# Will this change to a Trainium2 kernel pass its check?

The kernel runs 3 model parts in a row (siglip, confl, internlm) on the 8 cores of one Trainium2 chip. It is written with Tile and Bass and kept as a source tree under src/, which a build step joins into one file. The check builds it, runs it in the instruction-level simulator with the race detector on, and compares the outputs with a reference. The source before the change passes.

## The change

~~~diff
--- a/src/common/own.py
+++ b/src/common/own.py
@@ -49,4 +49,5 @@
 def launch(nc, a, s, h, k, W):
     nc.gpsimd.wait_ge(s.own_dve[h], 2 * k + 2)
     exchange.gather(nc, s, a[f"hall{h}"][:, :, 0:W], a[f"hsend{h}"][:, 0:W], s.gat[h])
+    nc.gpsimd.wait_ge(s.gat[h], ARRIVE * (k + 1))
 
--- a/src/schedule.py
+++ b/src/schedule.py
@@ -85,22 +85,19 @@
     tables.turn(nc, a, s)
     up1 = lambda h, hooks: ff.up(nc, a, s, stream, h, "f1", 10 + 4 * h, 2, C("b_f1up"), cplan.F1UP, hooks)
     down1 = lambda h, hooks: ff.down(nc, a, s, stream, h, "f1", 10 + 4 * h, (24 + 4 * h, 18 + 4 * h, 6), cplan.F1DOWN, hooks)
-    up1(0, {0: lambda: take(1), 2: lambda: go(1, 1, 0)})
+    up1(0, {0: lambda: take(1), 1: lambda: go(1, 1, 0)})
     down1(0, {0: lambda: out(1, 1)})
     nc.tensor.wait_ge(s.tab_dve, 3)
     key(0)
-    up1(1, {0: lambda: got(0, 2, "b_f1down", 0.5), 1: lambda: go(0, 2, 1), 3: lambda: out(0, 2)})
+    up1(1, {1: lambda: got(0, 2, "b_f1down", 0.5), 2: lambda: go(0, 2, 1), 3: lambda: out(0, 2)})
     down1(1, {})
     cqkv.project(nc, a, s, stream, 0, 3, (26, 6), C1, lambda: got(1, 2, "b_f1down", 0.5))
     go(1, 2, 1)
     out(1, 2)
     cqkv.rotate(nc, a, s, 0)
-    warm(nc, a, 16, 4)
     cqkv.project(nc, a, s, stream, 1, 3, (26, 6), C1)
     table(nc, a, ACT.Exp, 2)
-    warm(nc, a, 8, 4)
     cqkv.rotate(nc, a, s, 1)
-    nc.gpsimd.wait_ge(s.gat[1], 48)
     for h in range(2):
         outputs.send(nc, s, full[0], a[f"y0_{h}"][:, :], h, s.yout0)
     attn.run(nc, a, s, stream, 8, 4, (32, 26, 6), lambda h: got(h, 3, "b_o", 1.0), lambda h: go(h, 3, 2), lambda h: out(h, 3))
@@ -119,16 +116,18 @@
     iqkv.fold(nc, a, s, stream, C("ilm_g0"), 0)
     conv.taps(nc, a, s)
     iqkv.fold(nc, a, s, stream, C("ilm_g1"), 1)
-    warm(nc, a, 16, 2)
+    for c in (3, 4):
+        keys.chunk(nc, a, s, stream, c, (2, 3))
     conv.norm(nc, a, s, C1)
+    nc.tensor.wait_ge(s.kt_act, 10)
     for j, h in enumerate((1, 0)):
         conv.project(nc, a, s, stream, h, (40 + 4 * j, 30 + 2 * j, 10 + 2 * j), {})
     nc.tensor.wait_ge(s.cv_dve, 4)
-    key(3)
+    key(5)
     got(1, 4, "b_pw2", 1.0)
     go(1, 4, 3)
     out(1, 4)
-    for c in range(4, 8):
+    for c in range(6, 8):
         key(c)
     up2 = lambda j, h, hooks: ff.up(nc, a, s, stream, h, "f2", 18 + 4 * j, 5, C("b_f2up"), cplan.F2UP, hooks)
     down2 = lambda j, h, hooks: ff.down(nc, a, s, stream, h, "f2", 18 + 4 * j, (48 + 4 * j, 34 + 4 * j, 14), cplan.F2DOWN, hooks)
@@ -147,7 +146,6 @@
 def tail(nc, a, s, stream, full):
     got = lambda: chain.collect(nc, a, s, 0, 5, cplan.ROW["b_f2down"][1], 0.5, stream.at(cplan.B_F2))
     outputs.send(nc, s, full[1], a["y1_1"][:, :], 1, s.yout1)
-    warm(nc, a, 8, 1)
     iqkv.project(nc, a, s, 6, got)
     table(nc, a, ACT.Exp, 5)
     own.average(nc, a, s, 0, 5)
~~~

## Review

Nothing has been printed yet beyond the change itself, which moves a wait on s.gat, shifts hooks, drops warm calls and issues keys.chunk for chunks 3 and 4 earlier. This look asks how src/schedule.py orders these steps before the change.

~~~text
$ cat -n src/schedule.py | sed -n '1,80p'
1	from concourse import mybir
2	from src.common import consts, outputs, own, plan, vectors
3	from src.common.arena import Arena
4	from src.common.sems import Sems
5	from src.common.stream import Stream
6	from src.common.warm import table, warm
7	from src.confl import attn, chain, conv, ff, tables
8	from src.confl import plan as cplan
9	from src.confl import qkv as cqkv
10	from src.internlm import keys, mix, scores, spread
11	from src.internlm import plan as iplan
12	from src.internlm import qkv as iqkv
13	from src.siglip import entry
14	from src.siglip import layer as siglip
15	from src.siglip import plan as splan
16	ACT = mybir.ActivationFunctionType
17	BF = mybir.dt.bfloat16
18	TAIL = "junk hI it1 it2 rot vN snew qb qI sT im isum iP iPb idiag iPT hall1 ident ident32 ics iw_qkv kTc xown recv0 sel selg brow st mv tot nw tmp0 normO gsum y1_0 y1_1"
19	LAST = "vN idiag iPT v0 v1 v2 v3 mixI iw_o part0 recv0 perm y1_1 sel y2"
20	LATER = "y2 mixI y1_0 hI it1 it2 rot vN snew qb qI sT im isum iP iPb idiag iPT".split()
21	def prologue(nc, a, s, stream, ins, vs, vc, vt):
22	    splan.vectors(vs, ins)
23	    vectors.load(nc.scalar, vs, a["rowS"], s.vec_in)
24	    splan.load(nc, a, stream, ins)
25	    consts.make(nc, a, s)
26	    splan.load_rest(nc, a, stream, ins)
27	    pid = nc.sync.partition_id()
28	    cplan.load(nc, a, stream, ins, pid)
29	    cplan.vectors(vc, vt, ins, pid)
30	    iplan.vectors(vc, ins)
31	    vectors.load(nc.sync, vt, a["rowT"], s.vec_in3)
32	    vectors.load_columns(nc.sync, vc, a["colC"], s.vec_in2)
33	    iplan.keys(nc, a, stream, ins, 0)
34	    nc.tensor.wait_ge(s.con_dve, 1)
35	    ps, loaded = a.f32(7, vs.w), (s.vec_in, 16 * len(vs.loads))
36	    vectors.columns(nc, a, vs, a["rowS"], ps, loaded, s.vec_pe, slice(0, 18))
37	    nc.scalar.wait_ge(s.vec_pe, 1)
38	    nc.scalar.copy(a["biasA"][:, :], ps[:, 0:9])
39	    nc.scalar.copy(a["gainA"][:, :], ps[:, 9:18]).then_inc(s.col_act, 1)
40	    entry.residual_load(nc, a, s, ins, nc.gpsimd.partition_id())
41	    nc.tensor.wait_ge(s.col_act, 1)
42	    vectors.columns(nc, a, vs, a["rowS"], ps, loaded, s.vec_pe, slice(18, None))
43	def later_loads(nc, a, s, stream, ins):
44	    nc.sync.wait_ge(s.gat[1], 48)
45	    nc.sync.wait_ge(s.vec_pe, 3)
46	    iplan.keys(nc, a, stream, ins, 1)
47	    iplan.weights(nc, a, stream, ins)
48	    iplan.last(nc, a, stream, ins)
49	    nc.sync.wait_ge(s.dn_pe, 40)
50	    nc.sync.wait_ge(s.gat[1], 64)
51	    iplan.values(nc, a, stream, ins)
52	def blocks(nc, a, s, stream, vs, vc, vt, full):
53	    S, C = (lambda n: a["vecS"][:, vs.col[n] :]), (lambda n: a["vecC"][:, vc.col[n] :])
54	    C1 = lambda n: C(n)[:, 0:1]
55	    key = lambda c: keys.chunk(nc, a, s, stream, c, (4, 7))
56	    got = lambda h, k, row, factor: chain.collect(nc, a, s, h, k, cplan.ROW[row][1], factor, stream.at(cplan.ROW[row][0]))
57	    take = lambda h: chain.handover(nc, a, s, h, 1, 288, stream.at(splan.BD))
58	    go = lambda h, k, n: chain.settle(nc, a, s, h, k, n)
59	    out = lambda h, k: own.launch(nc, a, s, h, k, 256)
60	    def finish():
61	        vectors.keep(nc, a.f32(7, vs.w), a["vecS"][:, 0 : vs.w], (s.vec_pe, 2), s.vec_dve)
62	        for eng in (nc.scalar, nc.vector, nc.tensor):
63	            eng.wait_ge(s.vec_dve, 1)
64	    siglip.start(nc, a, s, stream, S("b_q"), finish)
65	    siglip.mixes(nc, a, s, stream)
66	    table(nc, a, ACT.Gelu_apprx_tanh, 0)
67	    sgo = lambda h: siglip.settle(nc, a, s, h)
68	    up_bias = a["vecS"][:, vs.col["b_up"] : vs.col["b_up"] + 4], S("b_up_t")
69	    siglip.up(nc, a, s, stream, 0, up_bias, {1: lambda: siglip.collect(nc, a, s, stream, 1), 2: lambda: sgo(1), 4: lambda: own.launch(nc, a, s, 1, 0, 288)})
70	    nc.tensor.wait_ge(s.at_x, 4)
71	    vectors.columns(nc, a, vt, a["rowT"], a.f32(4, 15), (s.vec_in3, 16), s.vec_pe)
72	    vectors.keep(nc, a.f32(4, 15), a["taps"][:, :], (s.vec_pe, 3), s.vec_dve)
73	    vectors.keep(nc, a["colC"][:, 0 : vc.w], a["vecC"][:, 0 : vc.w], (s.vec_in2, 16 * len(vc.loads)), s.vec_dve)
74	    for eng in (nc.scalar, nc.vector):
75	        eng.wait_ge(s.vec_dve, 3)
76	    tables.expand(nc, a, s, stream, a["taps"])
77	    siglip.down(nc, a, s, stream, 0, {})
78	    nc.tensor.wait_ge(s.vec_dve, 3)
79	    tables.norms(nc, a, s, stream)
80	    nc.vector.wait_ge(s.tab_act, 7)
~~~

The first lines of src/schedule.py show key(c) using keys.chunk with the pair (4, 7), out(h, k) using own.launch, and later_loads waiting on s.gat[1] from nc.sync at lines 44 and 50. Which steps surround the edited lines from 80 onward?

~~~text
$ cat -n src/schedule.py | sed -n '80,159p'
80	    nc.vector.wait_ge(s.tab_act, 7)
81	    siglip.up(nc, a, s, stream, 1, up_bias, {2: lambda: take(0), 4: lambda: go(0, 1, 0)})
82	    siglip.down(nc, a, s, stream, 1, {1: lambda: out(0, 1)})
83	    table(nc, a, ACT.Silu, 1)
84	    nc.tensor.wait_ge(s.tab_act, 7)
85	    tables.turn(nc, a, s)
86	    up1 = lambda h, hooks: ff.up(nc, a, s, stream, h, "f1", 10 + 4 * h, 2, C("b_f1up"), cplan.F1UP, hooks)
87	    down1 = lambda h, hooks: ff.down(nc, a, s, stream, h, "f1", 10 + 4 * h, (24 + 4 * h, 18 + 4 * h, 6), cplan.F1DOWN, hooks)
88	    up1(0, {0: lambda: take(1), 2: lambda: go(1, 1, 0)})
89	    down1(0, {0: lambda: out(1, 1)})
90	    nc.tensor.wait_ge(s.tab_dve, 3)
91	    key(0)
92	    up1(1, {0: lambda: got(0, 2, "b_f1down", 0.5), 1: lambda: go(0, 2, 1), 3: lambda: out(0, 2)})
93	    down1(1, {})
94	    cqkv.project(nc, a, s, stream, 0, 3, (26, 6), C1, lambda: got(1, 2, "b_f1down", 0.5))
95	    go(1, 2, 1)
96	    out(1, 2)
97	    cqkv.rotate(nc, a, s, 0)
98	    warm(nc, a, 16, 4)
99	    cqkv.project(nc, a, s, stream, 1, 3, (26, 6), C1)
100	    table(nc, a, ACT.Exp, 2)
101	    warm(nc, a, 8, 4)
102	    cqkv.rotate(nc, a, s, 1)
103	    nc.gpsimd.wait_ge(s.gat[1], 48)
104	    for h in range(2):
105	        outputs.send(nc, s, full[0], a[f"y0_{h}"][:, :], h, s.yout0)
106	    attn.run(nc, a, s, stream, 8, 4, (32, 26, 6), lambda h: got(h, 3, "b_o", 1.0), lambda h: go(h, 3, 2), lambda h: out(h, 3))
107	    table(nc, a, ACT.Sigmoid, 3)
108	    nc.tensor.wait_ge(s.dn_act, 30)
109	    nc.tensor.wait_ge(s.dn_dve, 10)
110	    key(1)
111	    conv.glu(nc, a, s, stream, 0, 4, C1)
112	    got(1, 3, "b_o", 1.0)
113	    go(1, 3, 2)
114	    out(1, 3)
115	    key(2)
116	    conv.glu(nc, a, s, stream, 1, 4, C1)
117	    table(nc, a, ACT.Silu, 4)
118	    nc.tensor.wait_ge(s.kt_act, 6)
119	    iqkv.fold(nc, a, s, stream, C("ilm_g0"), 0)
120	    conv.taps(nc, a, s)
121	    iqkv.fold(nc, a, s, stream, C("ilm_g1"), 1)
122	    warm(nc, a, 16, 2)
123	    conv.norm(nc, a, s, C1)
124	    for j, h in enumerate((1, 0)):
125	        conv.project(nc, a, s, stream, h, (40 + 4 * j, 30 + 2 * j, 10 + 2 * j), {})
126	    nc.tensor.wait_ge(s.cv_dve, 4)
127	    key(3)
128	    got(1, 4, "b_pw2", 1.0)
129	    go(1, 4, 3)
130	    out(1, 4)
131	    for c in range(4, 8):
132	        key(c)
133	    up2 = lambda j, h, hooks: ff.up(nc, a, s, stream, h, "f2", 18 + 4 * j, 5, C("b_f2up"), cplan.F2UP, hooks)
134	    down2 = lambda j, h, hooks: ff.down(nc, a, s, stream, h, "f2", 18 + 4 * j, (48 + 4 * j, 34 + 4 * j, 14), cplan.F2DOWN, hooks)
135	    up2(0, 1, {0: lambda: got(0, 4, "b_pw2", 1.0), 1: lambda: go(0, 4, 3), 3: lambda: out(0, 4)})
136	    down2(0, 1, {})
137	    up2(1, 0, {3: lambda: got(1, 5, "b_f2down", 0.5)})
138	    def last_norm():
139	        own.average(nc, a, s, 1, 5)
140	        chain.final(nc, a, s, 1, 5)
141	        spread.square(nc, a, s)
142	    def last_spread():
143	        spread.average(nc, a, s, 11)
144	        spread.normalize(nc, a, s)
145	    down2(1, 0, {0: last_norm, 2: last_spread, "last": lambda: spread.launch(nc, a, s)})
146	    nc.gpsimd.wait_ge(s.gat[1], 96)
147	def tail(nc, a, s, stream, full):
148	    got = lambda: chain.collect(nc, a, s, 0, 5, cplan.ROW["b_f2down"][1], 0.5, stream.at(cplan.B_F2))
149	    outputs.send(nc, s, full[1], a["y1_1"][:, :], 1, s.yout1)
150	    warm(nc, a, 8, 1)
151	    iqkv.project(nc, a, s, 6, got)
152	    table(nc, a, ACT.Exp, 5)
153	    own.average(nc, a, s, 0, 5)
154	    iqkv.rotate(nc, a, s, stream)
155	    chain.final(nc, a, s, 0, 5)
156	    nc.gpsimd.wait_ge(s.y_dve, 4)
157	    outputs.send(nc, s, full[1], a["y1_0"][:, :], 0, s.yout1)
158	    scores.cached(nc, a, s)
159	    scores.softmax(nc, a, s)
~~~

The first lines of src/schedule.py define key with pair (4, 7), while the change gives chunks 3 and 4 the pair (2, 3). What do the two numbers select in keys.chunk, and which waits does it make?

~~~text
$ cat -n src/internlm/keys.py | sed -n '1,70p'
1	from src.internlm import plan
2	GROUP = 8
3	def chunk(nc, a, s, stream, c, banks):
4	    t = nc.tensor
5	    t.wait_ge(*stream.at(plan.KEYS + c))
6	    for i in range(2):
7	        ps, n = a.b16(banks[i]), 2 * c + i
8	        if n > 1:
9	            t.wait_ge(s.kt_act, n - 1)
10	        for b in range(GROUP):
11	            x = t.transpose(ps[:, b * 128 : b * 128 + 128], a["kTc"][:, GROUP * n + b, :], a["ident"][:, :])
12	        x.then_inc(s.kt_pe, 1)
13	        nc.scalar.wait_ge(s.kt_pe, n + 1)
14	        nc.scalar.copy(a["kTc"][:, GROUP * n : GROUP * n + GROUP, :].rearrange("p b s -> p (b s)"), ps).then_inc(s.kt_act, 1)
~~~

The pair in keys.chunk (lines 7 to 14) selects PSUM banks for the transposes, with s.kt_act at n-1 guarding reuse by the same routine; no wait there covers another tenant of banks 2 and 3. What do own.launch and its neighbours wait for?

~~~text
$ cat -n src/common/own.py | sed -n '1,60p'
1	from concourse import mybir
2	from src.common import exchange
3	from src.common.exchange import ARRIVE
4	from src.common.rsqrt import rsqrt
5	ALU = mybir.AluOpType
6	BANK = 5
7	def total(nc, a, s, h, k, W, bias, *loaded):
8	    t, ps, recv, sel = nc.tensor, a.f32(BANK + h, W), a[f"recv{h}"], a["sel"]
9	    t.wait_ge(s.own_dve[h], 2 * k)
10	    for load in loaded:
11	        t.wait_ge(*load)
12	    t.matmul(ps[:, :], a["selg"][:, :], bias, start=True, stop=False, skip_group_check=True)
13	    for u in range(2):
14	        t.wait_ge(s.sct[h][u], ARRIVE * (k + 1))
15	        for g in range(4):
16	            i = t.matmul(ps[32 * g : 32 * g + 32, :], sel[:, u, :], recv[:, u, g * W : g * W + W], start=False, stop=u == 1, skip_group_check=True)
17	    i.then_inc(s.own_pe[h], 1)
18	def update(nc, a, s, h, k, W, factor=1.0):
19	    v, x = nc.vector, a["xown"][:, h, 0:W]
20	    v.wait_ge(s.own_pe[h], 2 * k + 1)
21	    v.scalar_tensor_tensor(x, a.f32(BANK + h, W), factor, x, ALU.mult, ALU.add)
22	    v.drain()
23	    rows(nc, a, s, h, W)
24	def rows(nc, a, s, h, W):
25	    v, st, mv = nc.vector, a["st"][:, h, :], a["mv"][:, h, :]
26	    v.bn_stats(st, a["xown"][:, h, 0:W])
27	    v.drain()
28	    v.bn_aggr(mv, st)
29	    v.drain()
30	    v.scalar_tensor_tensor(mv[:, 1:2], mv[:, 0:1], mv[:, 0:1], mv[:, 1:2], ALU.mult, ALU.add).then_inc(s.own_dve[h], 1)
31	def average(nc, a, s, h, k):
32	    nc.tensor.wait_ge(s.own_dve[h], 2 * k + 1)
33	    nc.tensor.matmul(a.f32(BANK + h, 2), a["gsum"][:, :], a["mv"][:, h, :], start=True, stop=True).then_inc(s.own_pe[h], 1)
34	def moments(nc, a, s, h, k, eps):
35	    v, ps, tot = nc.vector, a.f32(BANK + h, 2), a["tot"][:, h, :]
36	    v.wait_ge(s.own_pe[h], 2 * k + 2)
37	    v.tensor_scalar(tot[:, 1:2], ps[:, 1:2], eps, None, ALU.add)
38	    v.drain()
39	    v.scalar_tensor_tensor(tot[:, 2:3], ps[:, 0:1], ps[:, 0:1], tot[:, 1:2], ALU.mult, ALU.subtract)
40	    return ps[:, 0:1], rsqrt(v, tot[:, 2:3], a["nw"][:, h, :, 0:1])
41	def normalize(nc, a, s, h, k, W, eps, gain, bias):
42	    v, xn, tmp, K = nc.vector, a[f"xn{h}"][:, 0:W], a[f"tmp{h}"][:, 0:W], W // 32
43	    mean, r = moments(nc, a, s, h, k, eps)
44	    v.scalar_tensor_tensor(tmp, a["xown"][:, h, 0:W], mean, gain, ALU.subtract, ALU.mult)
45	    v.drain()
46	    v.scalar_tensor_tensor(xn, tmp, r, bias, ALU.mult, ALU.add)
47	    v.drain()
48	    v.transpose(a[f"hsend{h}"][:, 0:W].rearrange("p (c t) -> p c t", c=K), xn.rearrange("p (q c) -> p c q", c=K)).then_inc(s.own_dve[h], 1)
49	def launch(nc, a, s, h, k, W):
50	    nc.gpsimd.wait_ge(s.own_dve[h], 2 * k + 2)
51	    exchange.gather(nc, s, a[f"hall{h}"][:, :, 0:W], a[f"hsend{h}"][:, 0:W], s.gat[h])
~~~

keys.chunk line 5 waits on stream.at(plan.KEYS + c) and guards reuse of its banks with s.kt_act only. Which banks do conv.glu, conv.taps, conv.norm and conv.project use, and does anything order them against transposes into banks 2 and 3?

~~~text
$ cat -n src/confl/conv.py | sed -n '1,80p'
1	from concourse import mybir
2	from src.common import exchange, mlp, tokens
3	from src.common.exchange import ARRIVE
4	from src.common.rsqrt import rsqrt
5	from src.confl import plan
6	from src.confl.config import D, EPS, K, TAPS
7	ALU = mybir.AluOpType
8	ACT = mybir.ActivationFunctionType
9	AX = mybir.AxisListType
10	GLU = ((0, 1), (2, 3))
11	CV = (4, 7, 0, 1)
12	def glu(nc, a, s, stream, h, arrived, vec):
13	    t, hall, w = nc.tensor, a[f"hall{h}"], a["cw_pw1"]
14	    t.wait_ge(s.gat[h], ARRIVE * arrived)
15	    for i in (1, 0):
16	        t.wait_ge(*stream.at(plan.PW1U + i))
17	        for c in range(K):
18	            x = t.matmul(a.f32(GLU[h][i], 256), w[:, i, c, :], tokens.half(hall, c), start=c == 0, stop=c == K - 1)
19	        x.then_inc(s.glu_pe, 1)
20	    nc.scalar.wait_ge(s.glu_pe, 2 * h + 1)
21	    nc.scalar.activation(a["sig"][:, h, :], a.f32(GLU[h][1], 256), ACT.Sigmoid, bias=vec("b_gate")).then_inc(s.glu_act, 1)
22	    nc.vector.wait_ge(s.glu_act, h + 1)
23	    nc.vector.wait_ge(s.glu_pe, 2 * h + 2)
24	    nc.vector.scalar_tensor_tensor(a["uT"][:, 7 + 256 * h : 263 + 256 * h], a.f32(GLU[h][0], 256), vec("b_u"), a["sig"][:, h, :], ALU.add, ALU.mult).then_inc(s.glu_dve, 1)
25	def taps(nc, a, s):
26	    p, v = nc.tensor, nc.vector
27	    for t in range(4):
28	        p.wait_ge(s.glu_dve, 2 if t else 1)
29	        for j in range(TAPS):
30	            x = p.matmul(a.f32(CV[t], 128), a["uT"][:, t * 128 + j : t * 128 + j + 128], a["diag"][:, j, :], start=j == 0, stop=j == TAPS - 1)
31	        x.then_inc(s.cv_pe, 1)
32	        v.wait_ge(s.cv_pe, t + 1)
33	        v.bn_stats(a["cst"][:, t, :], a.f32(CV[t], 128))
34	        v.drain()
35	        v.bn_aggr(a["cmv"][:, t, :], a["cst"][:, t, :])
36	    mv, sq = a["cmv"], a["csq"][:, 0, :]
37	    v.drain()
38	    v.tensor_tensor(sq, mv[:, :, 0], mv[:, :, 0], ALU.mult)
39	    v.drain()
40	    v.tensor_tensor(mv[:, :, 1], mv[:, :, 1], sq, ALU.add).then_inc(s.cst_dve, 1)
41	    nc.gpsimd.wait_ge(s.cst_dve, 1)
42	    exchange.gather(nc, s, a["cstall"][:, :, :], mv[:, :, :].rearrange("p t z -> p (t z)"), s.conv)
43	def norm(nc, a, s, vec):
44	    v, tot, sq = nc.vector, a["ctot"], a["csq"][:, 0, :]
45	    v.wait_ge(s.conv, ARRIVE)
46	    v.tensor_reduce(tot[:, :, :], a["cstall"][:, :, :].rearrange("p r (t z) -> p z t r", z=2), AX.X, ALU.add)
47	    v.drain()
48	    v.tensor_scalar(tot[:, :, :], tot[:, :, :], 0.125, None, ALU.mult)
49	    v.drain()
50	    v.tensor_tensor(sq, tot[:, 0, :], tot[:, 0, :], ALU.mult)
51	    v.drain()
52	    v.scalar_tensor_tensor(tot[:, 1, :], sq, EPS, tot[:, 1, :], ALU.subtract, ALU.subtract)
53	    rs = rsqrt(v, tot[:, 1, :], a["csq"])
54	    v.drain()
55	    for t in range(4):
56	        h = t // 2
57	        v.tensor_scalar(a["cn"][:, t, :], a.f32(CV[t], 128), tot[:, 0, t : t + 1], rs[:, t : t + 1], ALU.subtract, ALU.mult).then_inc(s.cv_dve, 1)
58	        nc.tensor.wait_ge(s.cv_dve, t + 1)
59	        nc.tensor.transpose(a.b16(5 + h, 256)[:, (t % 2) * 128 : (t % 2) * 128 + 128], a["cn"][:, t, :], a["ident"][:, :]).then_inc(s.cv_tr, 1)
60	        if t % 2:
61	            nc.scalar.wait_ge(s.cv_tr, t + 1)
62	            nc.scalar.activation(a["mixT"][:, 0, h * 256 : h * 256 + 256], a.b16(5 + h, 256), ACT.Silu, bias=vec("b_dw"), scale=vec("g_dw")).then_inc(s.cv_act, 1)
63	def project(nc, a, s, stream, h, pieces, hooks):
64	    lhs = lambda m, u: a["mixT"][:, 0, h * 256 + u * 128 : h * 256 + u * 128 + 128]
65	    mlp.down(nc, a, s, h, pieces, D, lhs, [128], a["cw_pw2"], [(s.cv_act, h + 1)], stream.at(plan.PW2), True, hooks)
~~~

conv.py shows taps in banks 4, 7, 0 and 1, norm transposes in 5 and 6, and glu in 0 to 3 with PE waiting s.glu_dve at 2 in taps. Hazards named: tenants of banks 2 and 3, semaphore s.gat and a blocked gpsimd, moved hooks. The conv.py and own.py lines do not show how a gather is carried out or how s.gat is incremented. How does src/common/exchange.py issue a gather and a scatter, and what is ARRIVE?

~~~text
$ cat -n src/common/exchange.py | sed -n '1,60p'
1	ARRIVE = 16
2	def gather(nc, s, out, src, sem):
3	    return nc.gpsimd.remote_dma_broadcast_einops(out, src, remote_sem=sem, local_sem=s.sent, repeat="R p f -> S p R f")
4	def scatter(nc, s, out, src, sem):
5	    return nc.gpsimd.remote_dma_broadcast_einops(out, src, remote_sem=sem, local_sem=s.sent, rearrange="R (S i) u f -> S (R i) u f")
6	def credit(nc, s, sem, *bufs):
7	    i = nc.gpsimd.remote_sem_update_broadcast(sem, s.sent, release=list(bufs))
8	    assert i.ins.remote_sem_inc() == ARRIVE, i.ins.remote_sem_inc()
~~~

The moved hooks call chain.settle and chain.collect, and take(1), which stays at hook 0, calls chain.handover; their bodies were not shown yet. Which engines, banks, tiles and counts do these touch in src/confl/chain.py?

~~~text
$ cat -n src/confl/chain.py | sed -n '1,70p'
1	from src.common import own
2	from src.confl.config import EPS, W
3	MOVES = ((0, 0, 256, 0, 0), (1, 0, 32, 0, 256), (1, 32, 224, 1, 0), (2, 0, 64, 1, 224), (2, 64, 192, 2, 0), (3, 0, 96, 2, 192), (3, 96, 160, 3, 0))
4	def collect(nc, a, s, h, k, row, factor, *loaded):
5	    own.total(nc, a, s, h, k, W, a["brow"][:, row, 0:W], *loaded)
6	    own.update(nc, a, s, h, k, W, factor)
7	def handover(nc, a, s, h, k, Ws, *loaded):
8	    v, t, x, y, ps = nc.vector, nc.tensor, a["xown"][:, h, :], a[f"y0_{h}"], a.f32(own.BANK + h, Ws)
9	    own.total(nc, a, s, h, k, Ws, a["brow"][:, 1, 0:Ws], *loaded)
10	    v.wait_ge(s.own_pe[h], 2 * k + 1)
11	    v.tensor_tensor(y[:, :], ps, x[:, 0:Ws], own.ALU.add).then_inc(s.y_dve, 1)
12	    t.wait_ge(s.y_dve, h + 1)
13	    for g, lo, n, src, first in MOVES:
14	        i = t.matmul(ps[32 * g : 32 * g + 32, lo : lo + n], a["ident"][:, 32 * src : 32 * src + 32], y[:, first : first + n], start=True, stop=True, skip_group_check=True)
15	    i.then_inc(s.hand_pe, 1)
16	    v.wait_ge(s.hand_pe, h + 1)
17	    v.tensor_copy(x[:, 0:W], ps[:, 0:W])
18	    v.drain()
19	    own.rows(nc, a, s, h, W)
20	def norm(a, n):
21	    return (a["normL"][:, 2 * n, :], a["normL"][:, 2 * n + 1, :]) if n < 4 else (a["normO"][:, 0, :], a["normO"][:, 1, :])
22	def settle(nc, a, s, h, k, n):
23	    own.average(nc, a, s, h, k)
24	    own.normalize(nc, a, s, h, k, W, EPS, *norm(a, n))
25	def final(nc, a, s, h, k):
26	    v, x, tmp, (gain, bias) = nc.vector, a["xown"][:, h, 0:W], a[f"tmp{h}"][:, 0:W], norm(a, 4)
27	    mean, r = own.moments(nc, a, s, h, k, EPS)
28	    v.scalar_tensor_tensor(tmp, x, mean, gain, own.ALU.subtract, own.ALU.mult)
29	    v.drain()
30	    v.scalar_tensor_tensor(a[f"y1_{h}"][:, :], tmp, r, bias, own.ALU.mult, own.ALU.add).then_inc(s.y_dve, 1)
~~~

The src/schedule.py lines pass hooks into ff.up and ff.down but do not show where they run. Where in src/confl/ff.py does each hook number fall, and which banks do its matmuls use?

~~~text
$ cat -n src/confl/ff.py | sed -n '1,60p'
1	from concourse import mybir
2	from src.common import mlp
3	from src.confl.config import D, FF, K
4	ACT = mybir.ActivationFunctionType
5	def up(nc, a, s, stream, h, f, n, arrived, bias, load, hooks):
6	    cols = a[f"cw_{f}up"][:, :, :].rearrange("p c (q m) -> p c m q", m=len(FF))
7	    mlp.up(nc, a, s, h, n, K, lambda c, m: cols[:, c, m, :], FF, ACT.Silu, lambda m: bias[:, m : m + 1], arrived, stream.at(load), hooks)
8	def down(nc, a, s, stream, h, f, n, pieces, load, hooks):
9	    lhs = lambda m, u: a[f"hid{h}"][:, m, u * 128 : u * 128 + 128]
10	    ready = [(s.up_act, n + m + 1) for m in range(len(FF))]
11	    mlp.down(nc, a, s, h, pieces, D, lhs, FF, a[f"cw_{f}down"], ready, stream.at(load), False, hooks)
~~~

conv.project calls mlp.down at conv.py line 65, whose banks were not shown. Which banks, semaphores and hooks does src/common/mlp.py use, so that its meeting with key chunks in banks 2 and 3 can be judged?

~~~text
$ cat -n src/common/mlp.py | sed -n '1,70p'
1	from concourse import mybir
2	from src.common import exchange, tokens
3	from src.common.exchange import ARRIVE
4	ACT = mybir.ActivationFunctionType
5	def up(nc, a, s, h, n, K, w, sizes, func, bias, arrived, loaded, hooks):
6	    t, hall, hid = nc.tensor, a[f"hall{h}"], a[f"hid{h}"]
7	    t.wait_ge(s.gat[h], ARRIVE * arrived)
8	    t.wait_ge(*loaded)
9	    for m, rows in enumerate(sizes):
10	        ps = a.f32((n + m) % 2, 256)
11	        if n + m > 1:
12	            t.wait_ge(s.up_act, n + m - 1)
13	        for c in range(K):
14	            i = t.matmul(ps[0:rows, :], w(c, m), tokens.half(hall, c), start=c == 0, stop=c == K - 1)
15	        i.then_inc(s.up_pe, 1)
16	        nc.scalar.wait_ge(s.up_pe, n + m + 1)
17	        nc.scalar.activation(hid[0:rows, m, :], ps[0:rows, :], func, bias=bias(m)[0:rows, 0:1]).then_inc(s.up_act, 1)
18	        hooks.get(m, lambda: None)()
19	def pieces(D):
20	    return [(u, lo, min(512, D - lo)) for u in range(2) for lo in range(0, D, 512)]
21	def down(nc, a, s, h, n, D, lhs, sizes, w, ready, loaded, both, hooks, only=range(6)):
22	    t, part, count = nc.tensor, a[f"part{h}"], len(pieces(D)) // 2
23	    t.wait_ge(*loaded)
24	    t.wait_ge(s.dn_act, n[1])
25	    t.wait_ge(s.dn_dve, n[2])
26	    for q, (u, lo, cols) in enumerate(pieces(D)):
27	        if q not in only:
28	            continue
29	        ps, dve = a.f32(2 + q % 2, cols), both and q % 2
30	        if q > 1:
31	            t.wait_ge(*((s.dn_dve, n[2] + q // 2) if dve else (s.dn_act, n[1] + (q // 2 if both else q - 1))))
32	        for m, rows in enumerate(sizes):
33	            if q == 0 or (u == 1 and lo == 0):
34	                t.wait_ge(*ready[m] if q == 0 else ready[-1])
35	            i = t.matmul(ps, lhs(m, u), w[0:rows, m, lo : lo + cols], start=m == 0, stop=m == len(sizes) - 1)
36	        i.then_inc(s.dn_pe, 1)
37	        eng = nc.vector if dve else nc.scalar
38	        eng.wait_ge(s.dn_pe, n[0] + q + 1)
39	        out = part[:, u, lo : lo + cols]
40	        (eng.tensor_copy(out, ps) if dve else eng.copy(out, ps)).then_inc(s.dn_dve if dve else s.dn_act, 1)
41	        hooks.get(q, lambda: None)()
42	        if q % count == count - 1:
43	            u and hooks.get("last", lambda: None)()
44	            nc.gpsimd.wait_ge(s.dn_act, n[1] + (q // 2 if both else q) + 1)
45	            nc.gpsimd.wait_ge(s.dn_dve, n[2] + ((q + 1) // 2 if both else 0))
46	            exchange.scatter(nc, s, a[f"recv{h}"][:, u : u + 1, 0:D], part[:, u : u + 1, 0:D], s.sct[h][u])
~~~

The mlp.py lines place down in banks 2 and 3 with up in 0 and 1. The change keeps launches inside attn.run. Where in src/confl/attn.py do its launches stand?

~~~text
$ cat -n src/confl/attn.py | sed -n '1,80p'
1	from src.common import attention, mlp
2	from src.confl import plan
3	from src.confl.config import D, DH
4	def run(nc, a, s, stream, n, outs, pieces, collect, settle, launch):
5	    nc.tensor.wait_ge(s.rot_dve, 8)
6	    nc.tensor.wait_ge(s.rot_act, 4)
7	    rows = lambda hd: slice(64 * hd, 64 * hd + 64)
8	    q = lambda hd, t: a["qT"][rows(hd), 0, t * 128 : t * 128 + 128]
9	    k = lambda hd: a["kT"][rows(hd), 0, :]
10	    v = lambda c, hd: a["V"][:, c, hd * DH : hd * DH + DH]
11	    mix = lambda hd, h: a["mixT"][rows(hd), 0, h * 256 : h * 256 + 256]
12	    piece = lambda q: lambda: project(nc, a, s, stream, 0, outs, pieces, {}, range(2 * q, 2 * q + 2))
13	    attention.run(nc, a, s, n, q, k, v, mix, lambda hd: 0.0, DH, 64, {5: piece(0), 6: piece(1), 8: lambda: collect(0)})
14	    rest = tuple(x + y for x, y in zip(pieces, (4, 2, 2)))
15	    project(nc, a, s, stream, 1, outs, rest, {0: lambda: settle(0), "last": lambda: launch(0)})
16	def project(nc, a, s, stream, h, outs, pieces, hooks, only=range(4)):
17	    lhs = lambda m, u: a["mixT"][:, 0, h * 256 + u * 128 : h * 256 + u * 128 + 128]
18	    mlp.down(nc, a, s, h, pieces, D, lhs, [128], a["cw_o"], [(s.at_x, outs + 2 * h + 2)], stream.at(plan.WO), True, hooks, only)
~~~

own.launch also serves the siglip part, through hooks. Which gpsimd waits, credits and scatters stand around these launches in src/siglip/layer.py, and could the added wait on s.gat block one of them?

~~~text
$ cat -n src/siglip/layer.py | sed -n '1,75p'
1	from concourse import mybir
2	from src.common import attention, exchange, mlp, own, vectors
3	from src.siglip import entry, plan, qkv
4	from src.siglip.config import D, DH, EPS, FF, K, W
5	ACT = mybir.ActivationFunctionType
6	def start(nc, a, s, stream, rows, finish):
7	    qkv.fold(nc, a, s, stream)
8	    for pair in range(2):
9	        for j in range(2):
10	            entry.statistics(nc, a, 2 * pair + j, stream.at(plan.X0 + 2 * pair + j))
11	        entry.normalize(nc, a, s, pair)
12	        if pair == 0:
13	            qkv.scale(nc, a, s, 0)
14	        for j in range(2):
15	            entry.turn(nc, a, s, 2 * pair + j)
16	            entry.keep(nc, a, s, 2 * pair + j)
17	        if pair == 0:
18	            qkv.scale_k(nc, a, s)
19	            finish()
20	            qkv.biases(nc, a, s, rows)
21	        else:
22	            qkv.scale(nc, a, s, 2)
23	        qkv.keys(nc, a, s, pair)
24	    qkv.keep(nc, a, s)
25	    qkv.values(nc, a, s)
26	    entry.residual(nc, a, s)
27	def mixes(nc, a, s, stream):
28	    q = lambda hd, t: a["qT"][0:DH, hd, t * 128 : t * 128 + 128]
29	    k = lambda hd: a["kT"][0:DH, hd, :]
30	    v = lambda c, hd: a["V"][:, c, hd * DH : hd * DH + DH]
31	    mix = lambda hd, h: a["mixT"][0:DH, hd, h * 256 : h * 256 + 256]
32	    bias = lambda hd: a["qkvb"][0:DH, 4 + hd : 5 + hd]
33	    for sem in (s.qk_dve, s.qk_act, s.v_act, s.v_dve):
34	        nc.tensor.wait_ge(sem, 2)
35	    nc.gpsimd.wait_ge(s.v_pe, 4)
36	    exchange.credit(nc, s, s.free, *(a[n][:] for n in ("recv0", "recv1", "hall0", "hall1")))
37	    nc.gpsimd.wait_ge(s.free, exchange.ARRIVE)
38	    nc.vector.wait_ge(s.res_act, 2)
39	    nc.tensor.wait_ge(s.res_act, 2)
40	    vectors.spread(nc, a, (4, 7), a["brow"][:, 2:4, :], a["normS"], (stream.at(plan.GM), stream.at(plan.BM)), (s.tab_pe, 0), (s.tab_act, 0))
41	    nc.tensor.wait_ge(s.tab_act, 2)
42	    nc.vector.wait_ge(s.tab_act, 2)
43	    piece = lambda q: lambda: project(nc, a, s, stream, 0, {}, range(2 * q, 2 * q + 2))
44	    hooks = {5: piece(0), 6: piece(1), 7: piece(2), 8: lambda: collect(nc, a, s, stream, 0)}
45	    attention.run(nc, a, s, 0, q, k, v, mix, bias, DH, 0, hooks)
46	    project(nc, a, s, stream, 1, {0: lambda: settle(nc, a, s, 0), "last": lambda: own.launch(nc, a, s, 0, 0, W)})
47	def project(nc, a, s, stream, h, hooks, only=range(6)):
48	    lhs = lambda m, u: a["mixT"][0:DH, m, h * 256 + u * 128 : h * 256 + u * 128 + 128]
49	    ready = [(s.at_x, 2 * h + 1), (s.at_x, 2 * h + 2)]
50	    mlp.down(nc, a, s, h, (6 * h, 3 * h, 3 * h), D, lhs, [DH, DH], a["sw_o"], ready, stream.at(plan.WO), True, hooks, only)
51	def settle(nc, a, s, h):
52	    own.average(nc, a, s, h, 0)
53	    own.normalize(nc, a, s, h, 0, W, EPS, a["normS"][:, 0, :], a["normS"][:, 1, :])
54	def up(nc, a, s, stream, h, bias, hooks):
55	    cols = a["sw_up"][:, :, 0:512].rearrange("p c (q m) -> p c m q", m=4)
56	    w = lambda c, m: cols[:, c, m, :] if m < 4 else a["sw_up"][:, c, 512:538]
57	    mlp.up(nc, a, s, h, 5 * h, K, w, FF, ACT.Gelu_apprx_tanh, lambda m: bias[0][:, m : m + 1] if m < 4 else bias[1][:, 0:1], 1, stream.at(plan.UP), hooks)
58	def down(nc, a, s, stream, h, hooks):
59	    lhs = lambda m, u: a[f"hid{h}"][0 : FF[m], m, u * 128 : u * 128 + 128]
60	    ready = [(s.up_act, 5 * h + m + 1) for m in range(5)]
61	    nc.tensor.wait_ge(*stream.at(plan.DOWN_T))
62	    mlp.down(nc, a, s, h, (12 + 6 * h, 6 + 6 * h, 6), D, lhs, FF, a["sw_down"], ready, stream.at(plan.DOWN), False, hooks)
63	def collect(nc, a, s, stream, h):
64	    own.total(nc, a, s, h, 0, W, a["brow"][:, 0, 0:W], stream.at(plan.BO))
65	    own.update(nc, a, s, h, 0, W)
~~~

The layer.py, attn.py and mlp.py lines place the launches in layer.py line 46 and attn.py line 15 after the same half's scatters. No named hazard stays open on the lines read; vectors.py and Tile's Rust parts were not read. Does the changed kernel run as these lines suggest?

## Verdict

1. The change makes own.launch wait for its own gather on gpsimd, shifts hooks, drops four warms and moves key chunks 3 and 4 to banks 2 and 3 before conv.norm.
2. Blocked gpsimd: each launch follows the same half's scatters (attn.py 12-15, layer.py 43-46, mlp.py 41-46), so a gather needs nothing behind the new wait. The wait removed at schedule.py 103 (48) equals 16 x (2 + 1) in launch(1, 2), line 96.
3. Semaphore s.gat: the next gather on a half needs this core's next scatter (own.py 14), which gpsimd issues after the wait. No foreign increment can meet it.
4. Banks 2 and 3, the weightiest risk: glu(1) fills both (conv.py 10). DVE waits s.glu_act at 2 before raising s.glu_dve, and PE waits s.glu_dve at 2 in taps (line 28), ahead of chunk 3. The last copies raise s.kt_act to 10; PE waits for 10 before conv.project, whose mlp.down reuses both banks. Chunk 5 waits s.kt_act at 9, and s.cv_dve at 4 frees banks 4 and 7.
5. Hooks: bank 5 + h is apart from up's 0 and 1; handover still precedes settle, collect precedes settle, settle precedes launch.
6. The kernel likely passes.

Forecast: passes.

## The check

~~~text
tile_stack_siglip_confl_internlm.py: 37 modules, 1341 lines
Relative error of output 0 in the simulator: 3.627e-03
Relative error of output 1 in the simulator: 4.877e-03
Relative error of output 2 in the simulator: 6.304e-03
1 passed
~~~

## What the pass rests on

The changed kernel passed, with relative errors of 3.627e-03, 4.877e-03 and 6.304e-03, so the traced ordering held in this run. The pair (2, 3) for chunks 3 and 4 keeps them off the banks of conv.taps. Does the check fail when those chunks use banks 4 and 7 instead?

The bank pair (2, 3) keeps the transposes of chunks 3 and 4 off banks 4 and 7, where conv.taps leaves its first two results (CV, conv.py line 11) until conv.norm reads them on DVE (line 57). keys.chunk waits for its load and for s.kt_act, and neither is raised by DVE. With banks 4 and 7 no wait in the lines read orders PE's transposes against DVE's reads in taps and norm, so a data race on bank 4 or 7 should be reported.

~~~diff
--- a/src/schedule.py
+++ b/src/schedule.py
@@ -117,7 +117,7 @@
     conv.taps(nc, a, s)
     iqkv.fold(nc, a, s, stream, C("ilm_g1"), 1)
     for c in (3, 4):
-        keys.chunk(nc, a, s, stream, c, (2, 3))
+        keys.chunk(nc, a, s, stream, c, (4, 7))
     conv.norm(nc, a, s, C1)
     nc.tensor.wait_ge(s.kt_act, 10)
     for j, h in enumerate((1, 0)):
~~~

The race detector likely raises a RaceCondition on bank 4 or bank 7, between a PE transpose of keys.chunk and a DVE read in conv.taps line 33 or conv.norm line 57.

~~~text
tile_stack_siglip_confl_internlm.py: 37 modules, 1341 lines
E   concourse.bass_interp.WorkerRaceCondition: Worker process crashed during simulation: 1 (exit code 1), 2 (exit code 1), 3 (exit code 1), 4 (exit code 1), 5 (exit code 1), 6 (exit code 1), 7 (exit code 1), 8 (exit code 1)
E   Worker 1 raised bass_rust.PsumBankConflict: PSUM bank conflict (core 0): PE WRITE(bank4) and the earlier DVE READ(bank4) both use PSUM bank 4, partitions 0-31, and nothing orders them: the earlier instruction is DVE instruction #312 and engine PE is only synchronized with DVE instructions through #303. Two engines may not access one 2048-byte PSUM bank within the same 32-partition quadrant at the same time, reads included and whether or not their bytes overlap (here partitions 0-127 on DVE and 0-127 on PE): the bank is one single-ported RAM per partition and the hardware does not arbitrate. On trn2 the NEFF runs to completion and NRT reports TRAINIUM_NC_ERROR_TYPE_PSUM_COLLISION (NRT_EXEC_COMPLETED_WITH_ERR, code 1004), a colliding read can return corrupted data and a colliding Activation or DVE write is mostly dropped; measured for every pairing of a PE write, an Activation read or write and a DVE read or write in one block, clean across quadrants and across banks. Order the two with a semaphore wait, or put them on different banks. (neuron-cc's scheduler fences such pairs, in a
E   Prior Instruction I-2570 : DVE BNStats wait:S[cv_pe]>=1 out=[dt.float32@timed_kernel/cst_163_set:[[24, 128], [1, 6]]] in=[dt.float32@bank4_set:[[512, 128], [1, 128]]]  layer=timed_kernel
E   Current Instruction I-2652 :  PE Matmult wait:S[kt_act]>=5 out=[dt.bfloat16@bank4_set:[[1024, 128], [1, 128]]] in=[dt.bfloat16@timed_kernel/ident_94_set:[[128, 128], [1, 128]], dt.bfloat16@timed_kernel/kTc_204_set+6144:[[16384, 128], [1, 128]]] start_tensor_calc=True stop_tensor_calc=True is_transpose=True tile_size=(128, 128) tile_position=(0, 0)  layer=timed_kernel
E   Prior READ AP: PhysicalAccessPattern(ap=[[512, 128], [1, 128]], offset=0, dtype=dt.float32, dynamic_ap_info=None, memref='bank4', memsetref='bank4_set', shape_register=None, bass_ap=None)
E   Current WRITE AP: PhysicalAccessPattern(ap=[[1024, 128], [1, 128]], offset=0, dtype=dt.bfloat16, dynamic_ap_info=None, memref='bank4', memsetref='bank4_set', shape_register=None, bass_ap=None)
E   Prior Instruction Traceback:
E     File "test_sim_stack_siglip_confl_internlm.py", line 1161, in test_tile_stack_siglip_confl_internlm
E       _rtest()
E     File "test_sim_stack_siglip_confl_internlm.py", line 867, in test_tile_stack_siglip_confl_internlm
E       _ret = tile_stack_siglip_confl_internlm_kernel(tc, ins, outs)
E     File "src/main.py:6, in tile_stack_siglip_confl_internlm_kernel
E       schedule__run(tc, ins, outs)
E     File "src/schedule.py:170, in schedule__run
E       schedule__blocks(nc, a, s, stream, vs, vc, vt, full)
E     File "src/schedule.py:117, in schedule__blocks
E       confl_conv__taps(nc, a, s)
E     File "src/confl/conv.py:33, in confl_conv__taps
E       v.bn_stats(a["cst"][:, t, :], a.f32(confl_conv__CV[t], 128))
E   Current Instruction Traceback:
E     File "test_sim_stack_siglip_confl_internlm.py", line 1161, in test_tile_stack_siglip_confl_internlm
E       _rtest()
E     File "test_sim_stack_siglip_confl_internlm.py", line 867, in test_tile_stack_siglip_confl_internlm
E       _ret = tile_stack_siglip_confl_internlm_kernel(tc, ins, outs)
E     File "src/main.py:6, in tile_stack_siglip_confl_internlm_kernel
E       schedule__run(tc, ins, outs)
E     File "src/schedule.py:170, in schedule__run
E       schedule__blocks(nc, a, s, stream, vs, vc, vt, full)
E     File "src/schedule.py:120, in schedule__blocks
E       internlm_keys__chunk(nc, a, s, stream, c, (4, 7))
E     File "src/internlm/keys.py:11, in internlm_keys__chunk
E       x = t.transpose(ps[:, b * 128 : b * 128 + 128], a["kTc"][:, internlm_keys__GROUP * n + b, :], a["ident"][:, :])
E   (The other workers' errors are in this exception's `raised`, and on stderr.)
1 failed
~~~

## Why

The change passes with chunks 3 and 4 between conv.taps and conv.norm because src/schedule.py gives them banks 2 and 3, while conv.taps uses 4, 7, 0 and 1. Half 1 of conv.glu also uses banks 2 and 3; ACT and DVE read them before s.glu_dve reaches 2, which PE awaits in conv.taps. With banks 4 and 7 instead, the check failed: worker 1 raised PsumBankConflict, because nothing ordered chunk 3's PE transpose after DVE's bn_stats read of bank 4. The runs do not isolate the s.glu_dve wait, the s.kt_act wait at 10, the new s.gat wait or the moved hooks.

Here, key chunks after conv.taps held in banks 4 and 7 behind the s.cv_dve wait at 4, or ahead of it in 2 and 3, and failed ahead of it in 4 and 7.

Read before the verdict: src/schedule.py:1-80, src/schedule.py:80-159, src/internlm/keys.py:1-70, src/common/own.py:1-60, src/confl/conv.py:1-80, src/common/exchange.py:1-60, src/confl/chain.py:1-70, src/confl/ff.py:1-60, src/common/mlp.py:1-70, src/confl/attn.py:1-80, src/siglip/layer.py:1-75.
